# Will this change to a Trainium2 kernel pass its check?

The kernel runs 3 model parts in a row (lintf, moonenc, read2) on the 8 cores of one Trainium2 chip. It is written with Tile and Bass and kept as a source tree under src/, which a build step joins into one file. The check builds it, runs it in the instruction-level simulator with the race detector on, and compares the outputs with a reference. The source before the change passes.

## The change

~~~diff
--- a/src/lintf/mlp.py
+++ b/src/lintf/mlp.py
@@ -1,6 +1,7 @@
 from concourse import mybir
-from src.common import exchange, pipe, ready, stream, warm
+from src.common import exchange, pipe, ready, stream
 from src.lintf import config as C
+from src.read2 import table
 ACTF = mybir.ActivationFunctionType
 def up(e):
     pe, w = e.pe, e.sb("w_mup")
@@ -27,7 +28,7 @@
         eng = e.act if n else e.dve
         eng.wait_ge(e.sem("m_dn"), d + 1)
         (eng.copy(out, src) if n else eng.tensor_copy(out, src)).then_inc(e.sem(f"m_y{n}"), 1)
-def run(e, early, late, n):
+def run(e, early, late, n, units):
     s, sb = e.sem, e.sb
     done = {
         (s("m_up"), 4): [sb("h2T_a0")[:]],
@@ -47,8 +48,8 @@
             n = stream.feed(e, done, late, n)
             up(e)
             down(e)
-            warm.claim(e, done, 4)
-            warm.fill(e, 4, 8, last=True)
+            table.claim(e, done, *units, banks=[4, 5, 6, 7])
+            table.flips(e, *units, banks=[4, 5, 6, 7])
         for k in (0, 1):
             exchange.scatter(cc, sb(f"yr{k}")[:], sb(f"yT{k}")[:], "R p S c t -> S p R c t", slot=k)
     return n
--- a/src/moonenc/layer.py
+++ b/src/moonenc/layer.py
@@ -44,7 +44,7 @@
             warm.fill(e, 2, 8, last=True)
         exchange.scatter(cc, sb("m_mix_r")[:], sb("m_mixT")[:], "R p (S t) -> S p R t", block=True)
     return n
-def block(e, layer, x_name, loads, n, mid, units):
+def block(e, layer, x_name, loads, late, n, mid, units):
     s, sb, x, last = e.sem, e.sb, e.sb(x_name), layer == C.LAYERS - 1
     out = sb("m_y") if last else sb("m_x")
     got = sb("r_x") if last else sb("m_qkvT")
@@ -68,6 +68,8 @@
         with e.tc.tile_critical(name="moon_block", done=done):
             e.sp.wait_ge(s("b_o"), 1)
             n = stream.feed(e, done, loads, n)
+            e.sp.wait_ge(s("b_up"), 3)
+            n = stream.feed(e, done, late, n)
             mlp.project(e, x[:, 0:416])
             table.claim(e, done, *mid, banks=[6, 7], act_only=True)
             table.flips_on_act(e, mid[0], 0, mid[1], banks=[6, 7])
--- a/src/schedule.py
+++ b/src/schedule.py
@@ -18,15 +18,15 @@
         n = stream.section(e, lintf.residual(ins), n, "load_residual")
         n = front.run(e, [*lintf.middle(ins), *table[:2]], n)
         consts.table(e)
-        n = project.run(e, [*lintf.late(ins), *moonenc.small(ins)], n, (0, 5))
-        n = mlp.run(e, [*moonenc.up(ins, 0), *moonenc.bias(ins), *table[2:5]], [*moonenc.qkv(ins, 0), *table[5:6]], n)
+        n = project.run(e, [*lintf.late(ins), *moonenc.small(ins), *table[2:4]], n, (0, 5))
+        n = mlp.run(e, [*moonenc.up(ins, 0), *moonenc.bias(ins), *table[4:7]], [*moonenc.qkv(ins, 0), *table[7:8]], n, (5, 5))
         consts.pad(e)
-        handover.run(e, (5, 7))
+        handover.run(e, (10, 3))
         consts.moon(e)
-        n = layer.attention(e, [*moonenc.out(ins, 0), *moonenc.down(ins, 0), *table[6:10], *moonenc.qkv(ins, 1)], n, (12, 2))
-        n = layer.block(e, 0, "y0", [*moonenc.out(ins, 1), *read2.gains(ins), *table[10:12]], n, (14, 3), (17, 8))
-        n = layer.attention(e, [*moonenc.up(ins, 1), *moonenc.down(ins, 1)], n, (25, 0))
-        n = layer.block(e, 1, "m_x", [*read2.gate(ins), *read2.down(ins)], n, (25, 3), (28, 2))
+        n = layer.attention(e, [*moonenc.out(ins, 0), *moonenc.down(ins, 0), *table[8:9]], n, (13, 2))
+        n = layer.block(e, 0, "y0", [*moonenc.out(ins, 1), *moonenc.qkv(ins, 1), *read2.gains(ins), *table[9:10]], moonenc.up(ins, 1), n, (15, 3), (18, 3))
+        n = layer.attention(e, [*moonenc.down(ins, 1), *table[10:12]], n, (21, 2))
+        n = layer.block(e, 1, "m_x", [*read2.gate(ins), *read2.down(ins)], [], n, (23, 3), (26, 4))
         read2_run.before(e)
         read2_run.after(e, rows, outs)
         nc.sync.dma_start(outs[2][:, :], e.sb("r_out")[:])
~~~

## Review

The diff changes the block function in src/moonenc/layer.py: it gains a second feed named late and a wait on b_up for 3 between two feeds. This look opens that file to see which engines and semaphores surround the hunk. Which waits stand ahead of the feeds, and what else in the block uses b_up?

~~~text
$ cat -n src/moonenc/layer.py | sed -n '1,80p'
1	from concourse import mybir
2	from src.common import evac, exchange, ready, stream, warm
3	from src.moonenc import attend, config as C, mlp, norm, qkv
4	from src.read2 import table
5	ACTF = mybir.ActivationFunctionType
6	def attention(e, loads, n, units):
7	    s, sb, tiles = e.sem, e.sb, C.TILES
8	    done = {
9	        (s("a_v"), 2): [], (s("a_s"), 2 * tiles): [],
10	        (s("a_max"), 3 * tiles): [e.pairs[0][:], sb("m_max")[:]],
11	        (s("a_sT"), tiles): [sb("m_qkvT")[:], sb("m_negm")[:]],
12	        (s("a_p"), tiles): [e.pairs[1][:], e.pairs[2][:]],
13	        (s("a_mix"), tiles): [sb("m_vaug")[:], *(sb(f"m_pT{k}")[:] for k in range(3))],
14	        (s("a_mixn"), 4): [sb("m_inv")[:]],
15	        (s("a_mix_tp"), 2): [sb("m_mixn")[:]],
16	        (s("a_mixT0"), 1): [sb("m_mixT")[:], e.pairs[3][:]], (s("a_mixT1"), 1): [sb("m_mixT")[:], e.pairs[3][:]],
17	        (s("a_spare"), 1): [sb("spare")[:], sb("power")[:]],
18	    }
19	    ready.touch(e, e.pe, "ident", banks=range(8))
20	    with exchange.meet(e, [sb("m_mix_r")]) as cc:
21	        with e.tc.tile_critical(name="moon_attend", done=done):
22	            e.sp.wait_ge(s("a_s"), 1)
23	            n = stream.feed(e, done, loads, n)
24	            warm.claim(e, done, 2)
25	            attend.rowmax(e, 0)
26	            attend.values(e)
27	            for j in range(tiles):
28	                if j + 1 < tiles:
29	                    attend.rowmax(e, j + 1)
30	                attend.weights(e, j)
31	                if j == 5:
32	                    attend.divide(e, 0)
33	                if j > 0:
34	                    attend.mix(e, j - 1)
35	            attend.turn(e, 0)
36	            attend.mix(e, 5)
37	            attend.divide(e, 1)
38	            warm.fill(e, 2, 3)
39	            attend.turn(e, 1)
40	            evac.table(e, ACTF.Gelu_apprx_tanh).then_inc(s("a_spare"), 1)
41	            if units[1]:
42	                table.claim(e, done, *units, banks=[0, 1])
43	                table.flips(e, *units, banks=[0, 1])
44	            warm.fill(e, 2, 8, last=True)
45	        exchange.scatter(cc, sb("m_mix_r")[:], sb("m_mixT")[:], "R p (S t) -> S p R t", block=True)
46	    return n
47	def block(e, layer, x_name, loads, n, mid, units):
48	    s, sb, x, last = e.sem, e.sb, e.sb(x_name), layer == C.LAYERS - 1
49	    out = sb("m_y") if last else sb("m_x")
50	    got = sb("r_x") if last else sb("m_qkvT")
51	    chain = 8 if last else 15
52	    done = {
53	        (s("b_o"), 1): [sb("m_mix_r")[:], sb("mw_o")[:]],
54	        (s("b_ln"), chain): [x[:], sb("m_st")[:], sb("m_mv")[:], sb("m_n")[:], sb("m_gm")[:], e.pairs[0][:]],
55	        (s("b_xb"), 1): [sb("m_bdown")[:]],
56	        (s("b_up"), 3): [sb("mw_up")[:], sb("m_h2T")[:]],
57	        (s("b_hid"), 3): [e.pairs[1][:], e.pairs[2][:]],
58	        (s("b_dn"), 1): [sb("m_hid")[:], sb("mw_down")[:]],
59	        (s("b_y"), 1): [sb("m_xb")[:], sb("m_x")[:], out[:], e.pairs[2][:]],
60	    }
61	    done[(s("b_spare"), 1)] = [sb("spare")[:], sb("power")[:]]
62	    if not last:
63	        done[(s("b_ln"), chain)] += [sb("m_x")[:], sb("m_ga")[:]]
64	        qkv.claim(e, done)
65	    ready.touch(e, e.pe, "mw_o", "mw_up", "mw_down", banks=range(8))
66	    ready.touch(e, e.dve, x_name, "m_gm")
67	    with exchange.meet(e, [got], sems=2) as cc:
68	        with e.tc.tile_critical(name="moon_block", done=done):
69	            e.sp.wait_ge(s("b_o"), 1)
70	            n = stream.feed(e, done, loads, n)
71	            mlp.project(e, x[:, 0:416])
72	            table.claim(e, done, *mid, banks=[6, 7], act_only=True)
73	            table.flips_on_act(e, mid[0], 0, mid[1], banks=[6, 7])
74	            norm.to_features(e, sb("m_x")[:], sb("m_h2T")[:104], sb("m_gm")[:, layer, :], 1, s("b_ln"), 1)
75	            mlp.carry(e, layer)
76	            warm.claim(e, done, 4)
77	            warm.fill(e, 4, 4)
78	            mlp.up(e)
79	            mlp.down(e, out[:])
80	            if not last:
~~~

The look showed that e.sp waits b_o for 1 before the feed, and that b_up at 3 stands in done for mw_up and m_h2T; line 70 calls stream.feed. This look follows that call into src/common/stream.py. How does the feed issue its loads, what does it add to done, and what does the number n count?

~~~text
$ cat -n src/common/stream.py | sed -n '1,50p'
1	RING = 16
2	def feed(e, done, loads, first, queue=None):
3	    for k, (name, src, *view) in enumerate(loads, first):
4	        sem, dst = e.sem(f"ring{k % RING}"), e.sb(name)
5	        assert (sem, 16) not in done, f"{name}: more than {RING} loads in a section"
6	        done[(sem, 16)] = [dst[:]]
7	        (queue or e.sp).dma_start(view[0](dst) if view else dst[:], src).then_inc(sem, 16)
8	    return first + len(loads)
9	def section(e, loads, first, label, queue=None):
10	    done = {}
11	    with e.tc.tile_critical(name=label, done=done):
12	        return feed(e, done, loads, first, queue)
~~~

The first look at src/moonenc/layer.py stopped at line 80 inside the branch for a block that is not the last one; line 64 calls qkv.claim and line 67 opens an exchange on got. This look follows the rest of block. Which calls come after the down projection, and where do the units tuple and the exchange of got appear?

~~~text
$ cat -n src/moonenc/layer.py | sed -n '79,100p'
79	            mlp.down(e, out[:])
80	            if not last:
81	                warm.fill(e, 4, 10)
82	            if not last:
83	                norm.to_features(e, sb("m_x")[:], sb("m_hT")[:], sb("m_ga")[:, layer + 1, :], 1, s("b_ln"), 8)
84	                qkv.project(e, s("b_ln"), 15)
85	                qkv.rotate(e)
86	                qkv.flip(e)
87	            evac.table(e, ACTF.Exp).then_inc(s("b_spare"), 1)
88	            if units[1]:
89	                table.claim(e, done, *units, banks=[0, 1])
90	                table.flips(e, *units, banks=[0, 1])
91	            warm.fill(e, 4, 14 if last else 8, last=True)
92	        if last:
93	            for k, (lo, width) in enumerate(((0, 416), (416, 160))):
94	                exchange.gather(cc, got[:, lo : lo + width], out[0:16, 0:width], "R a f -> S (R a) f", slot=k)
95	        else:
96	            qkv.send(cc, e)
97	    return n
~~~

The feed keys its done entries by ring semaphore at 16. The diff moves moonenc.qkv(ins, 1) into the feed of block 0, and block calls qkv.claim at line 64 of layer.py, before its critical section opens, and qkv.project at line 84 inside it. Which tile does qkv.project read, and does anything in it wait for that load?

~~~text
$ cat -n src/moonenc/qkv.py | sed -n '1,75p'
1	from concourse import mybir
2	from src.common import exchange, pipe
3	from src.common.arena import BF
4	from src.moonenc import config as C
5	ALU = mybir.AluOpType
6	def project(e, chain, n):
7	    e.pe.wait_ge(chain, n)
8	    for k, bank in enumerate((4, 5, 3)):
9	        last = pipe.accumulate(e.pe, e.bank(bank, [96, 416]), [(e.sb("m_hT")[:, c, :], e.sb("mw_qkv")[:, c, k, :]) for c in range(C.KC)])
10	        if k:
11	            last.then_inc(e.sem("q_ps"), 1)
12	def rotate(e):
13	    v, s, rot, qk = e.dve, e.sem("q_rot"), e.sb("m_rot"), e.sb("m_qk")
14	    ps = e.bank(4, [96, 1024]).rearrange("p (n f) -> p n f", n=2)[:, :, 0:416].rearrange("p n (h d) -> p n h d", h=8)
15	    x = [ps[:, :, :, k : C.ROT : 2] for k in (0, 1)]
16	    cos, sin = (e.sb(n)[:].unsqueeze(1).unsqueeze(1).to_broadcast([96, 2, 8, 16]) for n in ("m_cos", "m_sin"))
17	    v.wait_ge(e.sem("q_ps"), 1)
18	    for k, (a, t) in enumerate(((x[0], cos), (x[1], sin), (x[1], cos), (x[0], sin))):
19	        last = v.tensor_tensor(rot[:, k], a, t, ALU.mult)
20	    last.then_inc(s, 1)
21	    v.wait_ge(s, 1)
22	    v.tensor_tensor(qk[:, :, :, 0 : C.ROT : 2], rot[:, 0], rot[:, 1], ALU.subtract)
23	    v.tensor_tensor(qk[:, :, :, 1 : C.ROT : 2], rot[:, 2], rot[:, 3], ALU.add).then_inc(s, 1)
24	    e.act.wait_ge(e.sem("q_ps"), 2)
25	    e.act.copy(e.sb("m_v")[:], e.bank(3, [96, 416])).then_inc(e.sem("q_cp"), 1)
26	    e.act.wait_ge(s, 1)
27	    e.act.copy(qk[:, :, :, C.ROT :], ps[:, :, :, C.ROT :]).then_inc(e.sem("q_cp"), 1)
28	def flip(e):
29	    ident, send = e.sb("ident"), e.sb("m_send")
30	    ps = [e.bank(bank, [52, 8, 96], BF) for bank in (2, 6, 7)]
31	    src = [e.sb("m_v")[:].rearrange("p (h d) -> p h d", h=8), e.sb("m_qk")[:, 0], e.sb("m_qk")[:, 1]]
32	    for k, slot in enumerate((2, 0, 1)):
33	        e.pe.wait_ge(e.sem("q_cp"), min(k + 1, 2))
34	        if k == 1:
35	            e.pe.wait_ge(e.sem("q_rot"), 2)
36	        pipe.transposes(e.pe, [(ps[k][:, h, :], src[k][:, h, :]) for h in range(8)], ident[:]).then_inc(e.sem("q_tp"), 1)
37	        eng = e.dve if k == 1 else e.act
38	        eng.wait_ge(e.sem("q_tp"), k + 1)
39	        (eng.tensor_copy if k == 1 else eng.copy)(send[:, :, slot, :], ps[k]).then_inc(e.sem(f"q_out{k % 2}"), 1)
40	def claim(e, done):
41	    s, sb = e.sem, e.sb
42	    done[(s("q_out0"), 1)] = [e.pairs[1][:]]
43	    done[(s("q_out0"), 2)] = [sb("m_send")[:], e.pairs[3][:]]
44	    done[(s("q_out1"), 1)] = [sb("m_send")[:], e.pairs[3][:]]
45	    done[(s("q_ps"), 2)] = [sb("m_hT")[:], sb("mw_qkv")[:]]
46	    done[(s("q_rot"), 2)] = [sb("m_rot")[:], sb("m_cos")[:], sb("m_sin")[:]]
47	    done[(s("q_cp"), 2)] = [e.pairs[2][:]]
48	    done[(s("q_tp"), 3)] = [sb("m_qk")[:], sb("m_v")[:], sb("ident")[:]]
49	def send(cc, e):
50	    out = e.sb("m_qkvT")[0:52].rearrange("p n (r t) -> p n r t", r=8)
51	    exchange.scatter(cc, out, e.sb("m_send")[:], "R p S n t -> S p n R t")
~~~

The feed loads lists built outside layer.py, and the diff passes moonenc.qkv, moonenc.up, moonenc.out, moonenc.down and read2.gains. This look asks where those functions are defined. Which tile names do they fill, and where are the weight tiles mw_qkv, mw_up and mw_o mentioned?

~~~text
$ grep -rnE 'def (qkv|up|out|down|gains|gate|small|late|bias|middle|loads)\(|mw_[a-z]+|mw_' src
src/common/arena.py:39:    **rows(116736, ("mw_up", [128, 4, 1664], BF), ("m_bdown", [96, 2, 416], BF), ("mw_o", [52, 8, 416], BF), ("mw_down", [128, 13, 416], BF)),
src/common/arena.py:40:    "qkv": rows(149504, ("mw_qkv", [104, 4, 3, 416], BF)),
src/moonenc/handover.py:14:    ready.touch(e, e.pe, "ident", "mw_qkv", banks=range(8))
src/moonenc/layer.py:53:        (s("b_o"), 1): [sb("m_mix_r")[:], sb("mw_o")[:]],
src/moonenc/layer.py:56:        (s("b_up"), 3): [sb("mw_up")[:], sb("m_h2T")[:]],
src/moonenc/layer.py:58:        (s("b_dn"), 1): [sb("m_hid")[:], sb("mw_down")[:]],
src/moonenc/layer.py:65:    ready.touch(e, e.pe, "mw_o", "mw_up", "mw_down", banks=range(8))
src/moonenc/mlp.py:7:    pipe.accumulate(e.pe, ps, [(e.sb("m_mix_r")[:, r, :], e.sb("mw_o")[:, r, :]) for r in range(8)]).then_inc(e.sem("b_o"), 1)
src/moonenc/mlp.py:14:def up(e):
src/moonenc/mlp.py:15:    w, h = e.sb("mw_up"), e.sb("m_h2T")
src/moonenc/mlp.py:24:def down(e, out):
src/moonenc/mlp.py:25:    ps, hid, w = e.bank(5, [96, 416]), e.sb("m_hid"), e.sb("mw_down")
src/moonenc/plan.py:1:def small(ins):
src/moonenc/plan.py:4:def qkv(ins, layer):
src/moonenc/plan.py:5:    return [("mw_qkv", ins[f"moonenc_w_{n}"][layer].rearrange("(p c) e -> p c e", c=4), lambda t, k=k: t[:, :, k, :]) for k, n in enumerate("qkv")]
src/moonenc/plan.py:6:def out(ins, layer):
src/moonenc/plan.py:7:    return [("mw_o", ins["moonenc_w_o"][layer].rearrange("(r p) n -> p r n", p=52))]
src/moonenc/plan.py:8:def up(ins, layer):
src/moonenc/plan.py:10:        ("mw_up", ins["moonenc_w_up"][layer].rearrange("(p c) n -> p c n", c=4), lambda t: t[:104]),
src/moonenc/plan.py:11:        ("mw_up", ins["moonenc_b_up"][layer : layer + 1, :], lambda t: t[104:105, 3, :]),
src/moonenc/plan.py:13:def down(ins, layer):
src/moonenc/plan.py:14:    return [("mw_down", ins["moonenc_w_down"][layer].rearrange("(p m) n -> p m n", m=13))]
src/moonenc/plan.py:15:def bias(ins):
src/moonenc/qkv.py:9:        last = pipe.accumulate(e.pe, e.bank(bank, [96, 416]), [(e.sb("m_hT")[:, c, :], e.sb("mw_qkv")[:, c, k, :]) for c in range(C.KC)])
src/moonenc/qkv.py:45:    done[(s("q_ps"), 2)] = [sb("m_hT")[:], sb("mw_qkv")[:]]
src/read2/plan.py:6:def gate(ins):
src/read2/plan.py:8:def gains(ins):
src/read2/plan.py:13:def down(ins):
src/lintf/mlp.py:5:def up(e):
src/lintf/mlp.py:16:def down(e):
src/lintf/plan.py:23:def middle(ins):
src/lintf/plan.py:30:def late(ins):
~~~

qkv.py showed that project reads mw_qkv at line 9 and waits, at line 7, for its chain semaphore alone; the feed of block 0 now writes mw_qkv, and line 65 of layer.py touches mw_o, mw_up and mw_down. Open hazards: that read, the b_up wait on e.sp, table banks and loads. What does ready.touch, imported in layer.py, make an engine wait for?

~~~text
$ cat -n src/common/ready.py | sed -n '1,50p'
1	def touch(e, eng, *names, banks=()):
2	    eng.keepalive_nop([eng.lower_ap(e.sb(name)[:]) for name in names])
3	    if banks:
4	        eng.clobber_nop([eng.lower_ap(e.pairs[p][:]) for p in sorted({k // 2 for k in banks})])
~~~

The diff imports table from src.read2 into src/lintf/mlp.py, replaces the warm calls there by table.claim and table.flips on banks 4 to 7, and changes the unit ranges in schedule.py after the (0, 5) of project.run. This look opens that module. Which semaphores, banks and engines do claim and flips use, and which loaded tiles do the units read?

~~~text
$ cat -n src/read2/table.py | sed -n '1,70p'
1	from src.common import pipe
2	from src.common.arena import BF
3	UNITS = 30
4	def _unit(e, q, bank):
5	    g, u = divmod(q, 5)
6	    if u < 4:
7	        k, c = 2 * g + u // 2, 2 * (u % 2)
8	        ps = e.bank(bank, [128, 2, 512], BF)
9	        blocks = [(ps[:, n, 128 * b : 128 * b + 128], e.sb(f"tab{k}")[:, b, 128 * (c + n) : 128 * (c + n) + 128]) for n in (0, 1) for b in range(4)]
10	        return blocks, [(e.sb(f"tabT{k}")[:, c : c + 2, :], ps)]
11	    ps = e.bank(bank, [64, 2, 512], BF)
12	    blocks = [(ps[:, n, 128 * b : 128 * b + 128], e.sb(f"tab{2 * g + n}")[:, b, 512:576]) for n in (0, 1) for b in range(4)]
13	    return blocks, [(e.sb(f"tabT{2 * g + n}")[0:64, 4, :], ps[:, n, :]) for n in (0, 1)]
14	def claim(e, done, first, count, banks, act_only=False):
15	    s = e.sem
16	    pieces = sorted({2 * (q // 5) + n for q in range(first, first + count) for n in ((q % 5) // 2,) * (q % 5 < 4) + (0, 1) * (q % 5 == 4)})
17	    kept = [*(e.pairs[p][:] for p in sorted({k // 2 for k in banks})), *(e.sb(f"tabT{k}")[:] for k in pieces)]
18	    if act_only:
19	        done[(s("u_ps"), count)] = [e.sb("ident")[:], *(e.sb(f"tab{k}")[:] for k in pieces)]
20	        done[(s("u_ev"), count)] = kept
21	    else:
22	        done[(s("t_ps"), count)] = [e.sb("ident")[:], *(e.sb(f"tab{k}")[:] for k in pieces)]
23	        for b in (0, 1):
24	            done[(s(f"t_ev{b}"), (count + 1 - b) // 2)] = kept
25	def flips(e, first, count, banks):
26	    s, ring = e.sem, len(banks)
27	    for k in range(count):
28	        blocks, moves = _unit(e, first + k, banks[k % ring])
29	        if k >= ring:
30	            e.pe.wait_ge(s(f"t_ev{k % 2}"), (k - ring) // 2 + 1)
31	        pipe.transposes(e.pe, blocks, e.sb("ident")[:]).then_inc(s("t_ps"), 1)
32	        eng = e.act if k % 2 else e.dve
33	        eng.wait_ge(s("t_ps"), k + 1)
34	        for out, src in moves:
35	            last = eng.copy(out, src) if k % 2 else eng.tensor_copy(out, src)
36	        last.then_inc(s(f"t_ev{k % 2}"), 1)
37	def flips_on_act(e, first, start, count, banks):
38	    s, ring = e.sem, len(banks)
39	    for k in range(start, start + count):
40	        blocks, moves = _unit(e, first + k, banks[k % ring])
41	        if k >= ring:
42	            e.pe.wait_ge(s("u_ev"), k - ring + 1)
43	        pipe.transposes(e.pe, blocks, e.sb("ident")[:]).then_inc(s("u_ps"), 1)
44	        e.act.wait_ge(s("u_ps"), k + 1)
45	        for out, src in moves:
46	            last = e.act.copy(out, src)
47	        last.then_inc(s("u_ev"), 1)
~~~

The diff gives run in src/lintf/mlp.py a units argument and puts the flips after down(e). The diff shows only fragments of that file. This look opens the whole file. Which banks and semaphores does the section hold in done, and do up and down use banks 4 to 7 as well?

~~~text
$ cat -n src/lintf/mlp.py | sed -n '1,58p'
1	from concourse import mybir
2	from src.common import exchange, pipe, ready, stream, warm
3	from src.lintf import config as C
4	ACTF = mybir.ActivationFunctionType
5	def up(e):
6	    pe, w = e.pe, e.sb("w_mup")
7	    for u in range(8):
8	        n, m = divmod(u, 4)
9	        ps, hT = e.bank(4 + u % 4, [128, 8, 48]), e.sb(f"h2T_a{n}")
10	        if u > 3:
11	            pe.wait_ge(e.sem("m_gelu"), u - 3)
12	        pipe.accumulate(pe, ps, [(w[:, c, m::4], hT[:, :, c, :]) for c in range(C.KC)]).then_inc(e.sem("m_up"), 1)
13	        e.act.wait_ge(e.sem("m_up"), u + 1)
14	        out = e.sb("hidT")[:, m, C.HALF * n : C.HALF * n + C.HALF].rearrange("p (r t) -> p r t", r=8)
15	        e.act.activation(out, ps, ACTF.Gelu_apprx_tanh, bias=e.sb("vec2")[:, C.BUP + m : C.BUP + m + 1]).then_inc(e.sem("m_gelu"), 1)
16	def down(e):
17	    pe, hid, w = e.pe, e.sb("hidT"), e.sb("w_mdown")
18	    for d in range(16):
19	        c, n = divmod(d, 2)
20	        ps = e.bank(d % 4, [128, 384])
21	        pe.wait_ge(e.sem("m_gelu"), 4 * n + 4)
22	        if c > 1:
23	            pe.wait_ge(e.sem(f"m_y{n}"), c - 1)
24	        half = slice(C.HALF * n, C.HALF * n + C.HALF)
25	        pipe.accumulate(pe, ps, [(w[:, m, 128 * c : 128 * c + 128], hid[:, m, half]) for m in range(C.MC)]).then_inc(e.sem("m_dn"), 1)
26	        out, src = e.sb(f"yT{c // 4}")[:, :, c % 4, 48 * n : 48 * n + 48], ps.rearrange("p (s t) -> p s t", s=8)
27	        eng = e.act if n else e.dve
28	        eng.wait_ge(e.sem("m_dn"), d + 1)
29	        (eng.copy(out, src) if n else eng.tensor_copy(out, src)).then_inc(e.sem(f"m_y{n}"), 1)
30	def run(e, early, late, n):
31	    s, sb = e.sem, e.sb
32	    done = {
33	        (s("m_up"), 4): [sb("h2T_a0")[:]],
34	        (s("m_up"), 8): [sb("h2T_a1")[:], sb("w_mup")[:]],
35	        (s("m_gelu"), 8): [sb("vec2")[:], e.pairs[2][:], e.pairs[3][:]],
36	        (s("m_y0"), 4): [sb("yT0")[:]], (s("m_y1"), 4): [sb("yT0")[:]],
37	        (s("m_dn"), 16): [sb("hidT")[:], sb("w_mdown")[:]],
38	        (s("m_y0"), 8): [sb("yT1")[:], e.pairs[0][:], e.pairs[1][:]], (s("m_y1"), 8): [sb("yT1")[:], e.pairs[0][:], e.pairs[1][:]],
39	    }
40	    ready.touch(e, e.pe, "w_mup", "w_mdown", banks=(4, 5, 6, 7))
41	    ready.touch(e, e.act, "vec2")
42	    with exchange.meet(e, [sb("yr0"), sb("yr1")], sems=2) as cc:
43	        with e.tc.tile_critical(name="lintf_mlp", done=done):
44	            e.sp.wait_ge(s("m_up"), 1)
45	            n = stream.feed(e, done, early, n)
46	            e.sp.wait_ge(s("m_up"), 8)
47	            n = stream.feed(e, done, late, n)
48	            up(e)
49	            down(e)
50	            warm.claim(e, done, 4)
51	            warm.fill(e, 4, 8, last=True)
52	        for k in (0, 1):
53	            exchange.scatter(cc, sb(f"yr{k}")[:], sb(f"yT{k}")[:], "R p S c t -> S p R c t", slot=k)
54	    return n
~~~

ready.touch names tiles in a no-op and, where banks are given, the pairs of those banks in a second one. table.py showed tab k read and tabT k written by unit groups of five, and lintf/mlp.py showed down waiting m_gelu at 8 before the flips reuse banks 4 to 7. The grep showed offsets in arena.py. Which bytes do tab, tabT, mw_up and mw_qkv take, and who else lies there?

~~~text
$ cat -n src/common/arena.py | sed -n '1,75p'
1	from concourse import mybir
2	BF, F32 = mybir.dt.bfloat16, mybir.dt.float32
3	SIZE = 212480
4	def rows(at, *specs):
5	    out = {}
6	    for name, shape, dtype in specs:
7	        n = 2 if dtype is BF else 4
8	        for d in shape[1:]:
9	            n *= d
10	        out[name] = (at, shape, dtype)
11	        at += n + 31 & ~31
12	    out["end"] = (at, None, None)
13	    return out
14	LINTF_FRONT = rows(
15	    55296,
16	    *((f"x{g}", [128, 2, 1024], BF) for g in range(3)),
17	    *((f"hn{i}", [128, 1024], BF) for i in range(6)),
18	    ("hT", [128, 8, 768], BF),
19	    ("wq", [128, 8, 128], BF), ("wk", [128, 8, 128], BF), ("wv", [128, 8, 128], BF),
20	    ("qz", [128, 2, 768], BF), ("kT", [128, 768], BF), ("vaug", [128, 6, 2, 65], BF),
21	    ("elu0", [128, 2, 256], F32), ("elu1", [128, 2, 256], F32),
22	    ("mixn", [128, 6, 128], BF), ("mixT", [128, 768], BF),
23	    ("in_st", [128, 6, 2, 6], F32), ("in_mv", [128, 6, 2], F32), ("den", [128, 4], F32),
24	)
25	LINTF_SCORES = rows(LINTF_FRONT["hn0"][0], *((f"sT{g}{h}", [128, 1408], BF) for g in range(2) for h in range(2)))
26	LINTF_MID = rows(
27	    116736,
28	    ("w_o", [128, 8, 1024], BF),
29	    ("w_mup", [128, 8, 512], BF), ("w_mdown", [128, 4, 1024], BF),
30	    ("h2T_a0", [128, 8, 8, 48], BF), ("h2T_a1", [128, 8, 8, 48], BF), ("hidT", [128, 4, 768], BF),
31	    ("yT0", [128, 8, 4, 96], BF), ("yT1", [128, 8, 4, 96], BF),
32	    ("yr0", [128, 8, 4, 96], BF), ("yr1", [128, 8, 4, 96], BF),
33	    ("mix_r", [128, 8, 96], BF),
34	    ("x_own", [96, 1024], BF), ("row", [96, 1024], BF), ("xb", [96, 1024], F32), ("res", [96, 1024], F32),
35	    ("h2n", [96, 1024], BF), ("h2T", [128, 2, 8, 48], BF),
36	)
37	LINTF_OUT = rows(LINTF_MID["h2n"][0], ("y0", [96, 1024], BF))
38	MOON_W = {
39	    **rows(116736, ("mw_up", [128, 4, 1664], BF), ("m_bdown", [96, 2, 416], BF), ("mw_o", [52, 8, 416], BF), ("mw_down", [128, 13, 416], BF)),
40	    "qkv": rows(149504, ("mw_qkv", [104, 4, 3, 416], BF)),
41	}
42	assert MOON_W["end"][0] <= 149504
43	MOON_W.update(MOON_W.pop("qkv"))
44	MOON = rows(
45	    161792,
46	    ("m_n", [96, 416], BF), ("m_hT", [104, 4, 96], BF), ("m_qkvT", [128, 3, 768], BF), ("m_qk", [96, 2, 8, 52], BF), ("m_v", [96, 416], BF),
47	    ("m_rot", [96, 4, 2, 8, 16], F32),
48	)
49	MOON_SEND = rows(MOON["end"][0], ("m_send", [52, 8, 3, 96], BF))
50	MOON_SMALL = rows(MOON_SEND["end"][0], ("m_vaug", [128, 6, 53], BF), ("m_negm", [128, 6], BF), ("m_inv", [128, 6], F32), ("m_max", [128, 6, 2], F32))
51	MOON_LATE = rows(
52	    180224,
53	    *((f"m_pT{k}", [128, 768], BF) for k in range(3)),
54	    ("m_mixn", [128, 6, 52], BF), ("m_mixT", [52, 768], BF), ("m_mix_r", [52, 8, 96], BF),
55	    ("m_hid", [128, 13, 96], BF), ("m_h2T", [128, 4, 96], BF),
56	)
57	MOON_X = rows(192512, ("m_x", [96, 416], F32), ("m_xb", [96, 416], F32))
58	MOON_OUT = rows(161792 + 832 + 768, ("m_y", [96, 416], BF))
59	TABLE = {
60	    **rows(0, *((f"tab{k}", [128, 4, 576], BF) for k in range(12))),
61	    **rows(55296, *((f"tabT{k}", [128, 5, 512], BF) for k in range(12))),
62	}
63	READ_W = {
64	    **rows(149504, ("r_wd1", [96, 8, 576], BF)),
65	    **rows(196096, ("r_wd0", [96, 8, 576], BF)),
66	    **rows(133120, ("r_gu", [96, 6, 2, 192], BF)),
67	    **rows(208384, ("r_go", [128, 576], BF), ("r_gm", [96, 6], BF)),
68	}
69	READ = {
70	    **rows(
71	        170880,
72	        ("r_x", [128, 576], BF), ("r_hT6", [96, 6, 128], BF), ("r_a", [128, 192], F32),
73	        ("r_hid", [128, 192], BF), ("r_hidT", [96, 2, 128], BF), ("r_rs", [128, 3], F32), ("r_rs2", [128, 2], F32), ("r_gm32", [96, 6], F32),
74	    ),
75	    **rows(
~~~

The feed and the read of mw_qkv now lie in one tile_critical section, opened at line 68 of layer.py, and no wait on a ring semaphore stands in qkv.project. This look searches the Tile library. Where is tile_critical defined, and where does it say what happens to accesses inside the section and to done?

~~~text
$ grep -rnE 'tile_critical|keepalive_nop|clobber_nop' lib/concourse
(library or docs, not printed)
~~~

arena.py gave mw_qkv offset 149504, after the end of mw_down by its assertion at line 42, and tab and tabT below 116736. The library grep pointed to line 849 of lib/concourse/tile_rust.pyi for tile_critical. Does its text say that the body is synchronised for the caller, and what does done release?

~~~text
$ cat -n lib/concourse/tile_rust.pyi | sed -n '845,924p'
(library or docs, not printed)
~~~

The stub lines showed the signature of tile_critical with its done argument, and did not say whether the body is synchronised. Two hazards stay open: the mw_qkv read in block 0, and the e.sp wait on b_up in block 1 with an empty late list. What do the docs pages say about tile_critical bodies and done?

~~~text
$ grep -rnE 'tile_critical|done=|critical (section|body)' docs
(library or docs, not printed)
~~~

The docs grep pointed to lines 118, 147 and 149 of docs/trainium-docs/programming-models/02-tile.md: a section body is raw, with no waits added between its instructions, even on one engine. The mw_qkv hazard is thus not covered by Tile, while the b_up wait in block 1 stays open. Does the check on the changed kernel report the mw_qkv read against its load?

## Verdict

1. The change moves moonenc.qkv(ins, 1), which writes mw_qkv (moonenc/plan.py:4-5), from the feed of attention 0 to that of block 0.
2. Before, those loads belonged to an earlier tile_critical section, so Tile could order them before block 0, where qkv.project reads mw_qkv (qkv.py:9, layer.py:84).
3. Now the loads and the read share the section opened at layer.py:68. Its body is raw: Tile puts no wait between one instruction of the body and another. The loads increment ring semaphores (stream.py:7); done gives the value at which later users find the tile finished. project waits at qkv.py:7 for b_ln at 15. The e.sp waits on b_o and b_up gate the start of loads, not their end. line 65 of layer.py does not touch mw_qkv, and a touch before the section could not cover a load inside it. The read is therefore unordered with the write: a data race.
4. Reload of mw_up: b_up at 3 is the count under which layer.py:56 lists mw_up in done; moonenc/mlp.py:14-23 was not read, so this stays likely safe.
5. Flips in lintf/mlp.py: down waits m_gelu at 8 (line 21) before banks 4 to 7 are reused; the fifth flip waits t_ev0 (table.py:30). Units 5 to 9 read tab2 and tab3, fed as table[2:4] in the section before, if the list is in order.
6. Open: in block 1 the late list is empty, so the second feed issues no load behind the e.sp wait on b_up; a semaphore race is possible, weighed lower.

Forecast: data race.

## The check

~~~text
tile_stack_lintf_moonenc_read2.py: 40 modules, 1423 lines
E   concourse.bass_interp.WorkerRaceCondition: Worker process crashed during simulation: 1 (exit code 1), 2 (exit code 1), 3 (exit code 1), 4 (exit code 1), 5 (exit code 1), 6 (exit code 1), 7 (exit code 1), 8 (exit code 1)
E   Worker 1 raised bass_rust.RaceCondition: Single-core race (core 0)
E   READ(timed_kernel/mw_qkv_989) without proper synchronization with prior op WRITE(timed_kernel/mw_qkv_989) that updates ring7 to 48, but this READ only waited on ring7 >= 32. The prior op is SDMA packets on HWDGE queue of SP (qSPDynamicHW) engines 0,1,2,3,4,5,6,7,8,9,10,11,12 (#55 on engine 0).
E   Prior Instruction I-1805 :  SP DMACopy wait:S[ring0]>=48 out=[dt.bfloat16@timed_kernel/mw_qkv_989_set:[[4992, 104], [1248, 4], [1, 416]]] in=[dt.bfloat16@moonenc_w_q_set+173056:[[416, 416], [1, 1], [1, 416]]] queue=qSPDynamicHW mode=Copy oob_is_err=True cce_op=AluOpType.bypass single_packet=False ant_dge_precooked=False  update:S[ring7]+=16 layer=timed_kernel
E   Current Instruction I-1987 :  PE Matmult wait:S[chain0]>=28 out=[dt.float32@pair2_set:[[1024, 96], [1, 416]]] in=[dt.bfloat16@timed_kernel/mw_qkv_989_set:[[4992, 104], [1, 416]], dt.bfloat16@timed_kernel/m_hT_1293_set:[[384, 104], [1, 96]]] start_tensor_calc=True stop_tensor_calc=False tile_size=(128, 128) tile_position=(0, 0)  layer=timed_kernel
E   Prior WRITE AP: PhysicalAccessPattern(ap=[[4992, 104], [1248, 4], [1, 416]], offset=0, dtype=dt.bfloat16, dynamic_ap_info=None, memref='timed_kernel/mw_qkv_989', memsetref='timed_kernel/mw_qkv_989_set', shape_register=None, bass_ap=None)
E   Current READ AP: PhysicalAccessPattern(ap=[[4992, 104], [1, 416]], offset=0, dtype=dt.bfloat16, dynamic_ap_info=None, memref='timed_kernel/mw_qkv_989', memsetref='timed_kernel/mw_qkv_989_set', shape_register=None, bass_ap=None)
E   Shadow view of prior WRITE:804
E   Shadow view of current READ:971
E   Prior Instruction Traceback:
E     File "test_sim_stack_lintf_moonenc_read2.py", line 1161, in test_tile_stack_lintf_moonenc_read2
E       _rtest()
E     File "test_sim_stack_lintf_moonenc_read2.py", line 867, in test_tile_stack_lintf_moonenc_read2
E       _ret = tile_stack_lintf_moonenc_read2_kernel(tc, ins, outs)
E     File "src/main.py:7, in tile_stack_lintf_moonenc_read2_kernel
E       schedule__run(tc, ins, outs)
E     File "src/schedule.py:27, in schedule__run
E       n = moonenc_layer__block(e, 0, "y0", [*moonenc_plan__out(ins, 1), *moonenc_plan__qkv(ins, 1), *read2_plan__gains(ins), *table[9:10]], moonenc_plan__up(ins, 1), n, (15, 3), (18, 3))
E     File "src/moonenc/layer.py:70, in moonenc_layer__block
E       n = common_stream__feed(e, done, loads, n)
E     File "src/common/stream.py:7, in common_stream__feed
E       (queue or e.sp).dma_start(view[0](dst) if view else dst[:], src).then_inc(sem, 16)
E   Current Instruction Traceback:
E     File "test_sim_stack_lintf_moonenc_read2.py", line 1161, in test_tile_stack_lintf_moonenc_read2
E       _rtest()
E     File "test_sim_stack_lintf_moonenc_read2.py", line 867, in test_tile_stack_lintf_moonenc_read2
E       _ret = tile_stack_lintf_moonenc_read2_kernel(tc, ins, outs)
E     File "src/main.py:7, in tile_stack_lintf_moonenc_read2_kernel
E       schedule__run(tc, ins, outs)
E     File "src/schedule.py:27, in schedule__run
E       n = moonenc_layer__block(e, 0, "y0", [*moonenc_plan__out(ins, 1), *moonenc_plan__qkv(ins, 1), *read2_plan__gains(ins), *table[9:10]], moonenc_plan__up(ins, 1), n, (15, 3), (18, 3))
E     File "src/moonenc/layer.py:86, in moonenc_layer__block
E       moonenc_qkv__project(e, s("b_ln"), 15)
E     File "src/moonenc/qkv.py:9, in moonenc_qkv__project
E       last = common_pipe__accumulate(e.pe, e.bank(bank, [96, 416]), [(e.sb("m_hT")[:, c, :], e.sb("mw_qkv")[:, c, k, :]) for c in range(moonenc_config__KC)])
E     File "src/common/pipe.py:4, in common_pipe__accumulate
E       last = pe.matmul(out, lhsT, rhs, start=k == 0, stop=k == len(pairs) - 1)
E   caused by RuntimeError: in instruction I-1987: OpDebugInfo(OpDebugInfoData { op_name: None, tensorizer_id: None, filename: Some("tile_stack_lintf_moonenc_read2.py"), lineno: Some(250), bass_funcname: Some("common_pipe__accumulate"), kernel_name: Some("test_tile_stack_lintf_moonenc_read2:timed_kernel"), 
E   (The other workers' errors are in this exception's `raised`, and on stderr.)
1 failed
~~~

## Finding the cause

The run answered that question: I-1987 on PE reads mw_qkv after waiting for ring7 at 32, while the load I-1805 raises ring7 to 48. The cure could be a PE wait for that load in block 0. Does any line of src/ already wait on a ring semaphore inside a section, and where are ring semaphores created?

~~~text
$ grep -rnE 'ring\{|ring[0-9]|"ring|RING|def sem|self\.sem|sem=' src
src/common/stream.py:1:RING = 16
src/common/stream.py:4:        sem, dst = e.sem(f"ring{k % RING}"), e.sb(name)
src/common/stream.py:5:        assert (sem, 16) not in done, f"{name}: more than {RING} loads in a section"
src/common/env.py:7:        self.base, self.placed, self.sems = nc.sbuf_base + 31 & ~31, {}, {}
src/common/env.py:14:    def sem(self, name):
src/common/env.py:16:        if name not in self.sems:
src/common/env.py:17:            self.sems[name] = self.tc.alloc_semaphore(name)
src/common/env.py:18:        return self.sems[name]
src/common/exchange.py:5:    n = cc.remote_dma_broadcast_einops(out, src, remote_sem=cc.sems[slot], repeat=pattern)
src/common/exchange.py:8:    n = cc.remote_dma_broadcast_einops(out, src, remote_sem=cc.sems[slot], rearrange=pattern)
src/lintf/project.py:45:    p.wait_ge(e.sem(f"ring{n % stream.RING}"), 16)
~~~

The docs grep had pointed to lines 118 to 160 of 02-tile.md for section bodies and done. A wait inside block 0 would need its value counted in the right way, and the wait of e.sp on b_up in block 1 is still open. From where do wait values in a body count?

~~~text
$ cat -n docs/trainium-docs/programming-models/02-tile.md | sed -n '116,166p'
(library or docs, not printed)
~~~

The diff feeds block 0 with out, qkv, gains and one table load before the late list. The ring numbers of those loads depend on how many entries each list has. This look opens the schedule that builds them. Which lists are passed to block 0, and which section follows it?

~~~text
$ cat -n src/schedule.py | sed -n '1,45p'
1	from concourse import mybir
2	from src.common import arena, consts, own, stream
3	from src.common.env import Env
4	from src.lintf import front, mlp, plan as lintf, project
5	from src.moonenc import handover, layer, plan as moonenc
6	from src.read2 import plan as read2, run as read2_run
7	def run(tc, ins, outs):
8	    e = Env(tc, ins, outs)
9	    nc, table = tc.nc, read2.table(ins)
10	    rows = [nc.dram_tensor(f"y{k}_rows", [768, outs[k].shape[1]], arena.BF) for k in (0, 1)]
11	    with nc.sbuf_tensor("arena", [128, arena.SIZE], mybir.dt.uint8), tc.manual_schedule():
12	        consts.build(e)
13	        n = stream.section(e, lintf.first(ins), 0, "load_first")
14	        n = stream.section(e, lintf.vectors(ins), n, "load_vectors", e.act)
15	        own.load(e, e.sb("x_own"), ins["lintf_x"])
16	        for name in ("cos", "sin"):
17	            own.load(e, e.sb(f"m_{name}"), ins[f"moonenc_{name}"])
18	        n = stream.section(e, lintf.residual(ins), n, "load_residual")
19	        n = front.run(e, [*lintf.middle(ins), *table[:2]], n)
20	        consts.table(e)
21	        n = project.run(e, [*lintf.late(ins), *moonenc.small(ins), *table[2:4]], n, (0, 5))
22	        n = mlp.run(e, [*moonenc.up(ins, 0), *moonenc.bias(ins), *table[4:7]], [*moonenc.qkv(ins, 0), *table[7:8]], n, (5, 5))
23	        consts.pad(e)
24	        handover.run(e, (10, 3))
25	        consts.moon(e)
26	        n = layer.attention(e, [*moonenc.out(ins, 0), *moonenc.down(ins, 0), *table[8:9]], n, (13, 2))
27	        n = layer.block(e, 0, "y0", [*moonenc.out(ins, 1), *moonenc.qkv(ins, 1), *read2.gains(ins), *table[9:10]], moonenc.up(ins, 1), n, (15, 3), (18, 3))
28	        n = layer.attention(e, [*moonenc.down(ins, 1), *table[10:12]], n, (21, 2))
29	        n = layer.block(e, 1, "m_x", [*read2.gate(ins), *read2.down(ins)], [], n, (23, 3), (26, 4))
30	        read2_run.before(e)
31	        read2_run.after(e, rows, outs)
32	        nc.sync.dma_start(outs[2][:, :], e.sb("r_out")[:])
~~~

The docs lines say that values count from the section's entry, that with done= Tile raises the body's own wait_ge on a listed semaphore by its count at entry, and that an increment of a listed semaphore is held until the count of the section before is complete. The grep pointed to line 45 of src/lintf/project.py, a wait on a ring semaphore. How does that line choose the ring and count?

~~~text
$ cat -n src/lintf/project.py | sed -n '34,80p'
34	            k = 4 * b + c
35	            last = fn(eng, h2T[:, :, k, :], ps[:, c, :].rearrange("p (n t) -> p n t", n=2), vec[:, C.GM + k : C.GM + k + 1], vec[:, C.BM + k : C.BM + k + 1])
36	        last.then_inc(e.sem(f"o_hT{b}"), 1)
37	def vectors(e):
38	    vec = e.sb("vec2")
39	    for name, at in (("gm", C.GM), ("bm", C.BM), ("bup", C.BUP)):
40	        last = e.pool.tensor_copy(vec[:, at : at + e.sb(name).shape[1]], e.sb(name)[:])
41	    last.then_inc(e.sem("o_vec"), 1)
42	def carry(e, n):
43	    p = e.pool
44	    p.wait_ge(e.sem("o_hn"), 1)
45	    p.wait_ge(e.sem(f"ring{n % stream.RING}"), 16)
46	    p.tensor_tensor(e.sb("xb")[:], e.sb("res")[:], e.sb("row")[:], ALU.add).then_inc(e.sem("o_xb"), 1)
47	def run(e, loads, n, units):
48	    s, sb = e.sem, e.sb
49	    done = {
50	        (s("o_ps"), 2): [sb("mix_r")[:], sb("w_o")[:]],
51	        (s("o_ln"), 6): [sb("o_st")[:], e.pairs[0][:]],
52	        (s("o_hn"), 1): [sb("o_mv")[:]],
53	        (s("o_tp"), 2): [sb("h2n")[:]],
54	        (s("o_hT0"), 1): [sb("h2T")[:], e.pairs[1][:], sb("vec2")[:]],
55	        (s("o_hT1"), 1): [sb("h2T")[:], e.pairs[1][:], sb("vec2")[:]],
56	        (s("o_xb"), 1): [sb("xb")[:], sb("row")[:], sb("res")[:]],
57	        (s("o_go"), 1): [],
58	        (s("o_vec"), 1): [sb(k)[:] for k in ("gm", "bm", "bup")],
59	        (s("o_spare"), 1): [sb("spare")[:], sb("power")[:]],
60	    }
61	    ready.touch(e, e.pe, "w_o", banks=(0, 1, 2, 3))
62	    ready.touch(e, e.dve, "xb")
63	    with exchange.meet(e, [sb("h2T_a0"), sb("h2T_a1")], sems=2) as cc:
64	        with e.tc.tile_critical(name="lintf_project", done=done):
65	            e.sp.wait_ge(s("o_go"), 1)
66	            last = stream.feed(e, done, loads, n)
67	            vectors(e)
68	            project(e)
69	            warm.fill(e, 4, 14)
70	            norm(e)
71	            carry(e, n)
72	            evac.table(e, ACTF.Gelu_apprx_tanh).then_inc(s("o_spare"), 1)
73	            table.claim(e, done, *units, banks=[4, 5, 6, 7])
74	            table.flips(e, *units, banks=[4, 5, 6, 7])
75	            warm.claim(e, done, 0, 4)
76	            warm.fill(e, 0, 16, last=True)
77	        for k in (0, 1):
78	            exchange.gather(cc, sb(f"h2T_a{k}")[:], sb("h2T")[:, k], "R p c t -> S p R c t", slot=k)
79	    return last
~~~

Line 166 of 02-tile.md opens the list of what the kernel itself must do beside done. The e.sp wait on b_up in block 1, where the late list is empty, is still open, and a cure that adds a PE wait must follow the same rules.

~~~text
$ cat -n docs/trainium-docs/programming-models/02-tile.md | sed -n '166,200p'
(library or docs, not printed)
~~~

schedule.py showed table as a list sliced per section and moonenc.up(ins, 1) as the late list of block 0. moonenc/mlp.py holds up and down. Which instructions increment b_up, and does count 3 follow the last read of mw_up?

~~~text
$ cat -n src/moonenc/mlp.py | sed -n '1,40p'
1	from concourse import mybir
2	from src.common import pipe
3	from src.moonenc import config as C
4	ALU, ACTF = mybir.AluOpType, mybir.ActivationFunctionType
5	def project(e, x):
6	    ps = e.bank(0, [96, 416])
7	    pipe.accumulate(e.pe, ps, [(e.sb("m_mix_r")[:, r, :], e.sb("mw_o")[:, r, :]) for r in range(8)]).then_inc(e.sem("b_o"), 1)
8	    e.dve.wait_ge(e.sem("b_o"), 1)
9	    e.dve.tensor_tensor(e.sb("m_x")[:], ps, x, ALU.add).then_inc(e.sem("b_ln"), 1)
10	    e.dve.wait_ge(e.sem("b_ln"), 1)
11	def carry(e, layer):
12	    e.pool.wait_ge(e.sem("b_ln"), 8)
13	    e.pool.tensor_tensor(e.sb("m_xb")[:], e.sb("m_x")[:], e.sb("m_bdown")[:, layer, :], ALU.add).then_inc(e.sem("b_xb"), 1)
14	def up(e):
15	    w, h = e.sb("mw_up"), e.sb("m_h2T")
16	    e.pe.wait_ge(e.sem("b_ln"), 8)
17	    for k, (lo, hi) in enumerate(((0, 5), (5, 10), (10, 13))):
18	        ps = e.bank(2 + k, [128, hi - lo, 96])
19	        for m in range(lo, hi):
20	            last = pipe.accumulate(e.pe, ps[:, m - lo, :], [(w[: 104 + (c == 3), c, m::13], h[: 104 + (c == 3), c, :]) for c in range(C.KC)])
21	        last.then_inc(e.sem("b_up"), 1)
22	        e.act.wait_ge(e.sem("b_up"), k + 1)
23	        e.act.activation(e.sb("m_hid")[:, lo:hi, :], ps, ACTF.Gelu_apprx_tanh).then_inc(e.sem("b_hid"), 1)
24	def down(e, out):
25	    ps, hid, w = e.bank(5, [96, 416]), e.sb("m_hid"), e.sb("mw_down")
26	    for m in range(C.MC):
27	        if m % 5 == 0:
28	            e.pe.wait_ge(e.sem("b_hid"), m // 5 + 1)
29	        last = e.pe.matmul(ps, hid[:, m, :], w[:, m, :], start=m == 0, stop=m == C.MC - 1)
30	    last.then_inc(e.sem("b_dn"), 1)
31	    e.dve.wait_ge(e.sem("b_dn"), 1)
32	    e.dve.wait_ge(e.sem("b_xb"), 1)
33	    e.dve.tensor_tensor(out, ps, e.sb("m_xb")[:], ALU.add).then_inc(e.sem("b_y"), 1)
34	    e.dve.wait_ge(e.sem("b_y"), 1)
~~~

The ring numbers in block 0 depend on the entries of each list, and plan.py lines 4 to 14 give one entry for out and three for qkv. Lines 8 to 12 of that file, the list for up, were only partly shown by the grep. How many entries have the lists out, qkv and up that block 0 feeds?

~~~text
$ cat -n src/moonenc/plan.py | sed -n '1,22p'
1	def small(ins):
2	    i = {k[8:]: v for k, v in ins.items() if k.startswith("moonenc_")}
3	    return [(f"m_{n.replace('_', '')}", i[n][:, :].rearrange("l (p c) -> p l c", c=4)) for n in ("g_a", "g_m")]
4	def qkv(ins, layer):
5	    return [("mw_qkv", ins[f"moonenc_w_{n}"][layer].rearrange("(p c) e -> p c e", c=4), lambda t, k=k: t[:, :, k, :]) for k, n in enumerate("qkv")]
6	def out(ins, layer):
7	    return [("mw_o", ins["moonenc_w_o"][layer].rearrange("(r p) n -> p r n", p=52))]
8	def up(ins, layer):
9	    return [
10	        ("mw_up", ins["moonenc_w_up"][layer].rearrange("(p c) n -> p c n", c=4), lambda t: t[:104]),
11	        ("mw_up", ins["moonenc_b_up"][layer : layer + 1, :], lambda t: t[104:105, 3, :]),
12	    ]
13	def down(ins, layer):
14	    return [("mw_down", ins["moonenc_w_down"][layer].rearrange("(p m) n -> p m n", m=13))]
15	def bias(ins):
16	    return [("m_bdown", ins["moonenc_b_down"][:, :].unsqueeze(0).to_broadcast([96, 2, 416]))]
~~~

plan.py showed one entry for out, three for qkv, two for up; the entries of gains were not in those lines. moonenc/mlp.py line 21 increments b_up after each group of matmuls, three times, so 3 follows the last read of mw_up. handover.run also calls for mw_qkv. Does it share qkv.project, so that a wait placed there would reach it?

~~~text
$ cat -n src/moonenc/handover.py | sed -n '1,60p'
1	from concourse import mybir
2	from src.common import evac, exchange, ready, warm
3	from src.lintf import fold
4	from src.moonenc import norm, qkv
5	from src.read2 import table
6	def run(e, units):
7	    s, sb = e.sem, e.sb
8	    done = {
9	        (s("f_ln"), 7): [sb("m_st")[:], sb("m_mv")[:], sb("m_n")[:], sb("m_ga")[:], e.pairs[1][:]],
10	        (s("f_ps"), 2): [sb("yr0")[:], sb("yr1")[:]],
11	        (s("f_y"), 2): [sb("y0")[:], sb("xb")[:], e.pairs[0][:]],
12	        (s("f_spare"), 1): [sb("spare")[:], sb("power")[:]],
13	    }
14	    ready.touch(e, e.pe, "ident", "mw_qkv", banks=range(8))
15	    ready.touch(e, e.dve, "xb", "m_ga", "m_cos", "m_sin")
16	    qkv.claim(e, done)
17	    with exchange.meet(e, [sb("m_qkvT")], stream="features") as cc:
18	        with e.tc.tile_critical(name="handover", done=done):
19	            fold.half(e, 0)
20	            warm.claim(e, done, 3)
21	            warm.fill(e, 3, 10)
22	            e.dve.wait_ge(s("f_y"), 1)
23	            norm.to_features(e, sb("y0")[:, 0:416], sb("m_hT")[:], sb("m_ga")[:, 0, :], 2, s("f_ln"), 0)
24	            qkv.project(e, s("f_ln"), 7)
25	            qkv.rotate(e)
26	            qkv.flip(e)
27	            fold.half(e, 1)
28	            evac.table(e, mybir.ActivationFunctionType.Exp).then_inc(s("f_spare"), 1)
29	            table.claim(e, done, *units, banks=[4, 5])
30	            table.flips(e, *units, banks=[4, 5])
31	            warm.fill(e, 3, 6, last=True)
32	        qkv.send(cc, e)
~~~

handover.py showed that line 24 also calls qkv.project, after mw_qkv was loaded in an earlier section, so a wait for this load belongs in block of layer.py and not in project. The b_up wait is in order: up raises b_up three times. Does a PE wait on the ring counts of the mw_qkv loads cure the race?

The message names PE I-1987, the first matmul of qkv.project (qkv.py:9), which reads mw_qkv having waited for ring7 at 32 although load I-1805 raises ring7 to 48. The change moved moonenc.qkv(ins, 1) from attention 0 to the feed of block 0 (schedule.py:27), whose loads stream.feed issues at layer.py:70 in the same tile_critical section as the project call at layer.py:86. A section body gets no waits between its own instructions; in attention 0 the load was earlier work, for which Tile added the wait. qkv.py:7 waits for b_ln at 15, which no load increments in the lines read. PE therefore can read before the three loads end. The patch adds a PE wait for each mw_qkv load, in the form of project.py:45.

~~~diff
--- a/src/moonenc/layer.py
+++ b/src/moonenc/layer.py
@@ -83,6 +83,9 @@
                 warm.fill(e, 4, 10)
             if not last:
                 norm.to_features(e, sb("m_x")[:], sb("m_hT")[:], sb("m_ga")[:, layer + 1, :], 1, s("b_ln"), 8)
+                for k, (name, *_) in enumerate(loads, n - len(late) - len(loads)):
+                    if name == "mw_qkv":
+                        e.pe.wait_ge(s(f"ring{k % stream.RING}"), 16)
                 qkv.project(e, s("b_ln"), 15)
                 qkv.rotate(e)
                 qkv.flip(e)
~~~

The race on mw_qkv should be gone, since PE then waits for all three loads, each at 16 counted from the section's entry. The check likely passes; the wait of e.sp on b_up does not block, because the up projection on PE needs nothing from the late loads of its own section.

~~~text
tile_stack_lintf_moonenc_read2.py: 40 modules, 1426 lines
Relative error of output 0 in the simulator: 3.109e-03
Relative error of output 1 in the simulator: 3.565e-03
Relative error of output 2 in the simulator: 8.569e-03
1 passed
~~~

## Why

The change moved the three layer-1 loads of mw_qkv in src/schedule.py from the feed of attention 0 to that of block 0. There stream.feed issues them on the SP queue in the same tile_critical section in which qkv.project reads the tile on PE. By 02-tile.md, Tile puts no wait between instructions of such a body. At src/moonenc/qkv.py:7 project waits for its chain semaphore, not for a ring semaphore. The first run reported a RaceCondition: the read had waited for ring7 at 32, while the load of moonenc_w_q raised it to 48. The patch added only PE waits on these loads' ring semaphores before project in src/moonenc/layer.py, and that run passed.

Here the layer-1 mw_qkv read held with its loads in an earlier section or with PE waits on their ring semaphores, and raced with neither.

Read before the verdict: src/moonenc/layer.py:1-80, src/common/stream.py:1-50, src/moonenc/layer.py:79-100, src/moonenc/qkv.py:1-75, src/common/ready.py:1-50, src/read2/table.py:1-70, src/lintf/mlp.py:1-58, src/common/arena.py:1-75, lib/concourse/tile_rust.pyi:845-924.
